# Will this change to a Trainium2 kernel pass its check?

The kernel runs 3 model parts in a row (pe, gru, lumina) on the 8 cores of one Trainium2 chip. It is written with Tile and Bass and kept as a source tree under src/, which a build step joins into one file. The check builds it, runs it in the instruction-level simulator with the race detector on, and compares the outputs with a reference. The source before the change passes.

## The change

~~~diff
--- a/src/common/sems.py
+++ b/src/common/sems.py
@@ -34,8 +34,8 @@
                     bank.append(Sem(tc, f"{engine}_{i}"))
                 assert not hasattr(self, name), name
                 setattr(self, name, bank[i].rebase())
-def close(nc, a, s, done, engines, early=(), dram=(), most=None, late=()):
-    named = [n for _, names in early for n in names]
+def close(nc, a, s, done, engines, early=(), dram=(), most=None, late=(), but=()):
+    named = [n for _, names in early for n in names] + list(but)
     for sem, names in early:
         done[(sem.sem, sem.n)] = a.whole(*names)
     if most:
--- a/src/lumina/mlp.py
+++ b/src/lumina/mlp.py
@@ -8,10 +8,11 @@
 def wires(tc):
     left = tc.alloc_semaphore("hid_left")
     return [Wire(tc, f"hid{m}", left) for m in CHUNKS]
-def hidden(nc, a, t, s, stream, tk, k):
+def hidden(nc, a, t, s, stream, tk, rows, k):
     if k == 0:
         for ticket in tk["lw_gu"]:
             stream.need(nc.tensor, ticket)
+        rows.need(nc.tensor)
     m, u = k // 2, k % 2
     s.sg.wait(nc.tensor, k - 1)
     s.hd.wait(nc.tensor, k - 1)
--- a/src/lumina/proj.py
+++ b/src/lumina/proj.py
@@ -5,9 +5,10 @@
     for odd in range(2):
         last = nc.vector.tensor_copy(t["lrb"][64 * odd : 64 * odd + 64, :, :], t["lrecv"][64:128, odd::2, 1, :])
     s.rb.up(last)
-def project(nc, a, t, s, stream, tk):
+def project(nc, a, t, s, stream, tk, heads):
     for ticket in tk["lw_o"]:
         stream.need(nc.tensor, ticket)
+    heads.need(nc.tensor)
     for i in range(12):
         if i == 8:
             s.rb.wait(nc.tensor, 1)
--- a/src/lumina/sections.py
+++ b/src/lumina/sections.py
@@ -48,28 +48,18 @@
             qkv.store_values(nc, a, t, s, u)
         attention.divide(nc, a, t, s)
         close(nc, a, s, done, "dve act pe", [(s.sd, ["lsend"])], [every])
-def early_rows(tc, a, t, k, stream, tk):
+def project(tc, a, t, k, ins, stream, tk, heads, rows, x):
     nc = tc.nc
-    s = Sems(tc, "le", own="yp fin", pe="pe")
-    done = {}
-    a.used.clear()
-    with tc.tile_critical(name="gru_early_rows", done=done):
-        gru_out.early(nc, a, t, k, s, stream, tk)
-        gru_out.store_early(nc, a, t, s)
-        s.pe.wait(nc.sync, 1)
-        close(nc, a, s, done, "act pe", [(s.yp, ["gyp"])])
-def project(tc, a, t, k, ins, stream, tk, heads):
-    nc = tc.nc
-    s = Sems(tc, "lo", own="ho xs fin", pe="pj fm mp px", act="rl rp mr", dve="rb m4 xt xm st fi fo hs hr m1 pr")
+    s = Sems(tc, "lo", own="ho xs yp fin", pe="pj fm mp px pe", act="rl rp mr", dve="rb m4 xt xm st fi fo hs hr m1 pr")
     done = {}
     a.used.clear()
     with tc.tile_critical(name="lumina_projection", done=done):
         tk["lw_down"] = [load.mlp_down(nc, t, ins, stream, 0)]
-        heads.need(nc.vector, nc.tensor)
+        heads.need(nc.vector)
         proj.pair_up(nc, t, s)
         s.m1.up(nc.vector.memset(t["lone"][:, :], 1.0))
         proj.permutation(nc, t, k, s)
-        proj.project(nc, a, t, s, stream, tk)
+        proj.project(nc, a, t, s, stream, tk, heads)
         proj.add(nc, a, t, s, stream, tk)
         ln.stats(nc, t, s, t["lxm"][:, :])
         ln.mix(nc, a, t, k, s, 2)
@@ -79,18 +69,26 @@
         ln.turn(nc, s, t["lh2_own"][:, :, :], t["lh2"][:, :])
         proj.deal(nc, a, t, s)
         mod.spread_own(nc, a, t, s)
-        warm(nc, a, t, 14, 5)
-        close(nc, a, s, done, "dve pe act", [(s.ho, ["lh2_own"]), (s.xs, ["lxs"])])
+        s.ho.wait(nc.gpsimd, 1)
+        rows.put(nc, t["lh2_all"][:, :, :, :], t["lh2_own"][:, :, :], repeat="R p q i -> S p R q i")
+        s.xs.wait(nc.gpsimd, 1)
+        x.put(nc, t["lx_all"][:, :], t["lxs"][:, :], rearrange="R (S i) f -> S (R i) f")
+        gru_out.early(nc, a, t, k, s, stream, tk)
+        gru_out.store_early(nc, a, t, s)
+        warm(nc, a, t, 6, 5)
+        for wire, names in ((rows, ["lh2_own", "lh2_all"]), (x, ["lxs", "lx_all"])):
+            done[(wire.left, wire.n)] = a.whole(*names)
+        close(nc, a, s, done, "dve pe act", [(s.yp, ["gyp"])], but=["lh2_own", "lh2_all", "lxs", "lx_all"])
 def last(tc, a, t, k, ins, stream, tk, rows, chunks, x):
     nc = tc.nc
     s = Sems(tc, "lm", own="hd y0 y1 fin", pe="pg pd", act="sg", dve="yt")
     done = {}
     a.used.clear()
     with tc.tile_critical(name="lumina_mlp", done=done):
-        rows.need(nc.tensor, nc.sync)
+        rows.need(nc.sync)
         tk["lw_down"].append(load.mlp_down(nc, t, ins, stream, 1))
         for i in mlp.STEPS:
-            mlp.hidden(nc, a, t, s, stream, tk, i)
+            mlp.hidden(nc, a, t, s, stream, tk, rows, i)
             mlp.silu(nc, a, t, s, i)
             mlp.multiply(nc, a, t, s, i)
         for m in mlp.CHUNKS:
--- a/src/schedule.py
+++ b/src/schedule.py
@@ -64,14 +64,10 @@
         tc.no_sync_barrier()
         heads.send(tc, (t["lrecv"][:, :, :, :], t["lsend"][:, :, :, :]), rearrange="R p S n i -> S p R n i")
         tc.no_sync_barrier()
-        sections.early_rows(tc, a, t, k, stream, tk)
         for buf in (y0_g, y0_e):
             pe_out.store(nc, buf, outs[0], pid == 0)
         tc.no_sync_barrier()
-        sections.project(tc, a, t, k, ins, stream, tk, heads)
-        tc.no_sync_barrier()
-        rows2.send(tc, (t["lh2_all"][:, :, :, :], t["lh2_own"][:, :, :]), repeat="R p q i -> S p R q i")
-        x.send(tc, (t["lx_all"][:, :], t["lxs"][:, :]), rearrange="R (S i) f -> S (R i) f")
+        sections.project(tc, a, t, k, ins, stream, tk, heads, rows2, x)
         tc.no_sync_barrier()
         first.send(2, gru_out.sends(t, y1), [y1[:, :]])
     tc.no_sync_barrier()
~~~

## Review

The diff merges early_rows into project, moves the two row exchanges from schedule.py into the critical section, and moves waits of the wires. This read of src/schedule.py asks how the sections, wires and barriers are ordered before the change.

~~~text
$ cat -n src/schedule.py | sed -n '1,80p'
1	from src.common import exchange
2	from src.common.arena import Arena
3	from src.common.consts import Consts
4	from src.common.first import QUIET, to_first
5	from src.common.sems import Sems
6	from src.common.stream import Stream
7	from src.gru import out as gru_out
8	from src.gru import section as gru_section
9	from src.gru.plan import PLAN as GRU_PLAN
10	from src.lumina import attention_true_max as l_true_max
11	from src.lumina import load as l_load
12	from src.lumina import mlp, mod, sections
13	from src.lumina import out as l_out
14	from src.lumina.plan import EARLY as LUMINA_EARLY
15	from src.lumina.plan import PLAN as LUMINA_PLAN
16	from src.pe import attention_true_max, back, front, load, mlp_section
17	from src.pe import out as pe_out
18	from src.pe.plan import PLAN as PE_PLAN
19	def run(tc, ins, outs):
20	    nc = tc.nc
21	    Sems.start()
22	    a = Arena(nc)
23	    k = Consts(tc, a)
24	    t = a.place(PE_PLAN)
25	    a.place(LUMINA_EARLY)
26	    a.place(GRU_PLAN)
27	    a.place(LUMINA_PLAN)
28	    nc.vector.memset(t["ones"][:, :], 1.0)
29	    nc.vector.memset(t["V"][:, :, 64:128], 1.0)
30	    k.early(nc)
31	    k.sums(nc)
32	    tc.no_sync_barrier()
33	    stream = Stream(tc)
34	    rows, heads, rows2, x = (exchange.Wire(tc, n) for n in ("rows", "heads", "rows2", "x"))
35	    chunks = mlp.wires(tc)
36	    def before_mix():
37	        tk = front.section(tc, a, t, k, ins, stream)
38	        tc.no_sync_barrier()
39	        load.own_rows(nc, t, ins)
40	        pid = nc.sync.partition_id()
41	        tc.no_sync_barrier()
42	        attention_true_max.again(tc, a, t, k)
43	        return tk, (pid, nc.scalar.partition_id())
44	    tk, (pid, pid_act) = exchange.scatter(tc, [(t["recv"][:, :, :], t["send"][:, :, :])], body=before_mix)
45	    back.section(tc, a, t, k, ins, stream, tk)
46	    every = mod.gather(tc, t)
47	    mlp_section.section(tc, a, t, k, ins, stream, tk, every)
48	    tc.no_sync_barrier()
49	    (y0_g, y0_e), y1 = pe_out.buffers(nc), gru_out.buffer(nc)
50	    flag = l_true_max.load_flag(nc, t)
51	    tc.no_sync_barrier()
52	    with to_first(tc, [x[:, :] for x in (y0_g, y0_e, y1)], 3, "y") as first:
53	        gru_section.section(tc, a, t, k, ins, stream, tk)
54	        tc.no_sync_barrier()
55	        first.send(0, pe_out.send_g(t, y0_g), [y0_g[:, :]], QUIET)
56	        tc.no_sync_barrier()
57	        rows.send(tc, (t["hn_all"][:, :, :, :], t["hn_own"][:, :, :]), repeat="R p q i -> S p R q i")
58	        tc.no_sync_barrier()
59	        first.send(1, pe_out.send_e(t, y0_e), [y0_e[:, :]])
60	        tc.no_sync_barrier()
61	        sections.attend(tc, a, t, k, ins, stream, tk, every, rows)
62	        l_load.own_mod5(nc, t, every, pid)
63	        l_true_max.again(tc, a, t, k, flag)
64	        tc.no_sync_barrier()
65	        heads.send(tc, (t["lrecv"][:, :, :, :], t["lsend"][:, :, :, :]), rearrange="R p S n i -> S p R n i")
66	        tc.no_sync_barrier()
67	        sections.early_rows(tc, a, t, k, stream, tk)
68	        for buf in (y0_g, y0_e):
69	            pe_out.store(nc, buf, outs[0], pid == 0)
70	        tc.no_sync_barrier()
71	        sections.project(tc, a, t, k, ins, stream, tk, heads)
72	        tc.no_sync_barrier()
73	        rows2.send(tc, (t["lh2_all"][:, :, :, :], t["lh2_own"][:, :, :]), repeat="R p q i -> S p R q i")
74	        x.send(tc, (t["lx_all"][:, :], t["lxs"][:, :]), rearrange="R (S i) f -> S (R i) f")
75	        tc.no_sync_barrier()
76	        first.send(2, gru_out.sends(t, y1), [y1[:, :]])
77	    tc.no_sync_barrier()
78	    l_out.send(tc, t, lambda: sections.last(tc, a, t, k, ins, stream, tk, rows2, chunks, x))
79	    tc.no_sync_barrier()
80	    nc.sync.dma_start(out=outs[1][:, :], in_=y1[:, :], cond=pid == 0, max_dma_last_dim=2048)
~~~

schedule.py lines 67 to 78 showed the order: early_rows, two stores, project, rows2.send, x.send, first.send, then l_out.send with last as body. This read of src/common/sems.py asks how Sems numbers its semaphores, what rebase and close do, and what the named list guards.

~~~text
$ cat -n src/common/sems.py | sed -n '1,75p'
1	ENGINES = {"pe": "tensor", "act": "scalar", "dve": "vector", "pool": "gpsimd"}
2	class Sem:
3	    def __init__(self, tc, name):
4	        self.sem = tc.alloc_semaphore(name)
5	        self.n = self.base = 0
6	        self.seen = {}
7	    def rebase(self):
8	        self.base = self.n
9	        return self
10	    def count(self):
11	        return self.n - self.base
12	    def up(self, inst, by=1):
13	        inst.then_inc(self.sem, by)
14	        self.n += by
15	        return self.count()
16	    def wait(self, engine, value):
17	        key = str(engine.engine)
18	        value += self.base
19	        if value > self.base and value > self.seen.get(key, 0):
20	            engine.wait_ge(self.sem, value)
21	            self.seen[key] = value
22	class Sems:
23	    banks = {}
24	    @classmethod
25	    def start(cls):
26	        cls.banks.clear()
27	    def __init__(self, tc, section, own="", **by_engine):
28	        for name in own.split():
29	            setattr(self, name, Sem(tc, f"{section}_{name}"))
30	        for engine, names in by_engine.items():
31	            bank = self.banks.setdefault(engine, [])
32	            for i, name in enumerate(names.split()):
33	                if i == len(bank):
34	                    bank.append(Sem(tc, f"{engine}_{i}"))
35	                assert not hasattr(self, name), name
36	                setattr(self, name, bank[i].rebase())
37	def close(nc, a, s, done, engines, early=(), dram=(), most=None, late=()):
38	    named = [n for _, names in early for n in names]
39	    for sem, names in early:
40	        done[(sem.sem, sem.n)] = a.whole(*names)
41	    if most:
42	        done[(most.sem, most.n)] = a.touched(*named, *late)
43	    for e in engines.split():
44	        s.fin.up(getattr(nc, ENGINES[e]).drain(fusable=True))
45	    done[(s.fin.sem, s.fin.n)] = (a.whole(*late) if most else a.touched(*named)) + list(dram)
~~~

sems.py lines 30 to 45 showed shared per-engine banks and the done lists. This read of src/lumina/sections.py asks what project and early_rows do before the change.

~~~text
$ cat -n src/lumina/sections.py | sed -n '1,80p'
1	from src.common.sems import Sems, close
2	from src.common.warm import warm
3	from src.gru import out as gru_out
4	from src.lumina import attention, ln, load, mlp, mod, proj, qkv
5	def attend(tc, a, t, k, ins, stream, tk, every, rows):
6	    nc = tc.nc
7	    s = Sems(tc, "la", own="sd fin", pe="pj pv ms st2 po mp", act="q0 lr rs ex ln rc mr", dve="h2 on vs sq qg tt ro gr")
8	    done = {}
9	    a.used.clear()
10	    with tc.tile_critical(name="lumina_attention", done=done):
11	        tk |= load.rows(nc, t, every, stream)
12	        tk["lw_o"] += [load.w_o_rest(nc, t, ins, stream, 0)] + load.w_o(nc, t, ins, stream, range(2, 8))
13	        rows.need(nc.tensor)
14	        for j in range(3):
15	            qkv.project(nc, a, t, s, j)
16	        qkv.means_and_turns(nc, a, t, k, s, (0, 1))
17	        qkv.values(nc, a, t, s, 0)
18	        qkv.means_and_turns(nc, a, t, k, s, (2,))
19	        qkv.values(nc, a, t, s, 1)
20	        for h in range(3):
21	            attention.scores(nc, a, t, s, h)
22	        warm(nc, a, t, 4)
23	        for h in range(3):
24	            attention.weigh(nc, a, t, s, h)
25	        s.gr.wait(nc.tensor, 1)
26	        for i in range(3):
27	            mod.spread_rows(nc, a, t, s, stream, tk, i)
28	        for j in range(3):
29	            qkv.add_bias(nc, a, t, s, j)
30	        qkv.root(nc, a, t, k, s, (0, 1))
31	        qkv.root(nc, a, t, k, s, (2,))
32	        for i in range(2):
33	            attention.exponentials(nc, a, t, s, i)
34	        attention.invert(nc, a, t, s)
35	        for i in range(3):
36	            mod.store_rows(nc, a, t, s, i)
37	        s.gr.up(nc.vector.tensor_copy(t["lgroup"][:, :].rearrange("k (g m) -> k g m", g=4), k.ident32[0:4, 0:4].unsqueeze(2).broadcast_to([4, 4, 32])))
38	        s.on.up(nc.vector.memset(t["lV"][:, :, :], 1.0))
39	        nc.vector.memset(t["lsend"][0:64, :, 1, :], 0.0)
40	        s.on.wait(nc.vector, 1)
41	        rows.need(nc.vector)
42	        qkv.spread(nc, t, s)
43	        for j in range(3):
44	            qkv.scale_square(nc, t, s, j)
45	        qkv.turn(nc, a, t, s, (0, 1))
46	        qkv.turn(nc, a, t, s, (2,))
47	        for u in range(2):
48	            qkv.store_values(nc, a, t, s, u)
49	        attention.divide(nc, a, t, s)
50	        close(nc, a, s, done, "dve act pe", [(s.sd, ["lsend"])], [every])
51	def early_rows(tc, a, t, k, stream, tk):
52	    nc = tc.nc
53	    s = Sems(tc, "le", own="yp fin", pe="pe")
54	    done = {}
55	    a.used.clear()
56	    with tc.tile_critical(name="gru_early_rows", done=done):
57	        gru_out.early(nc, a, t, k, s, stream, tk)
58	        gru_out.store_early(nc, a, t, s)
59	        s.pe.wait(nc.sync, 1)
60	        close(nc, a, s, done, "act pe", [(s.yp, ["gyp"])])
61	def project(tc, a, t, k, ins, stream, tk, heads):
62	    nc = tc.nc
63	    s = Sems(tc, "lo", own="ho xs fin", pe="pj fm mp px", act="rl rp mr", dve="rb m4 xt xm st fi fo hs hr m1 pr")
64	    done = {}
65	    a.used.clear()
66	    with tc.tile_critical(name="lumina_projection", done=done):
67	        tk["lw_down"] = [load.mlp_down(nc, t, ins, stream, 0)]
68	        heads.need(nc.vector, nc.tensor)
69	        proj.pair_up(nc, t, s)
70	        s.m1.up(nc.vector.memset(t["lone"][:, :], 1.0))
71	        proj.permutation(nc, t, k, s)
72	        proj.project(nc, a, t, s, stream, tk)
73	        proj.add(nc, a, t, s, stream, tk)
74	        ln.stats(nc, t, s, t["lxm"][:, :])
75	        ln.mix(nc, a, t, k, s, 2)
76	        ln.unmix(nc, a, t, s, 2)
77	        ln.rstd(nc, t, k, s)
78	        ln.normalize_second(nc, t, s)
79	        ln.turn(nc, s, t["lh2_own"][:, :, :], t["lh2"][:, :])
80	        proj.deal(nc, a, t, s)
~~~

sections.py showed early and deal in two tile_critical sections before the change. This read of src/gru/out.py asks which tiles early and store_early read and write.

~~~text
$ cat -n src/gru/out.py | sed -n '1,70p'
1	from concourse import mybir
2	from src.common.arena import BF
3	from src.gru import config as c
4	ALU = mybir.AluOpType
5	HALVES = ((0, 512), (512, 256))
6	def half(a, n):
7	    return a.bank(7, HALVES[n][1], rows=slice(64 * n, 64 * n + 64))
8	def early(nc, a, t, k, s, stream, tk):
9	    pe = nc.tensor
10	    for ticket in tk["gb_o"]:
11	        stream.need(pe, ticket)
12	    for n, (at, w) in enumerate(HALVES):
13	        pe.matmul(half(a, n), lhsT=k.ident[0:64, 0:64], rhs=t["y_g"][0:64, at : at + w], start=True, stop=False, skip_group_check=True)
14	        pe.matmul(half(a, n), lhsT=t["ones"][0:1, 0:64], rhs=t["gb_o"][:, at : at + w], start=False, stop=False, skip_group_check=True)
15	    for q in range(c.K):
16	        for n, (at, w) in enumerate(HALVES):
17	            last = pe.matmul(half(a, n), lhsT=t["gst"][:, q, 0:64], rhs=t["gw_o"][:, q, at : at + w], start=False, stop=q == c.K - 1, skip_group_check=True)
18	    s.pe.up(last)
19	def store_early(nc, a, t, s):
20	    s.pe.wait(nc.scalar, 1)
21	    for n, (at, w) in enumerate(HALVES):
22	        s.yp.up(nc.scalar.copy(t["gyp"][:, at : at + w], half(a, n)))
23	def last(nc, a, t, s, stream, tk):
24	    for ticket in tk["gw_o"]:
25	        stream.need(nc.tensor, ticket)
26	    s.r.wait(nc.tensor, c.STEPS)
27	    for q in range(c.K):
28	        s.hm.wait(nc.tensor, 2 * c.STEPS + 1 + q // 3)
29	        for g in range(c.FOLD):
30	            last = nc.tensor.matmul(a.bank(0, c.W, rows=slice(32 * g, 32 * g + 32)), lhsT=t["gst"][:, q, 64:96], rhs=t["gw_o"][:, q, c.W * g : c.W * g + c.W], start=q == 0, stop=q == c.K - 1, skip_group_check=True)
31	    s.pl.up(last)
32	def unfold(nc, a, t, s):
33	    s.yl.wait(nc.tensor, 1)
34	    for half in range(2):
35	        last = nc.tensor.matmul(a.bank(3, c.W, at=c.W * half), lhsT=t["gpick"][:, half, :], rhs=t["gy4"][:, :], start=True, stop=True, skip_group_check=True)
36	    s.pu.up(last)
37	def picks(nc, t, k, s):
38	    for half in range(2):
39	        pick = k.ident.rearrange("p (j b i) -> p j b i", j=2, b=2)[:, :, half, :]
40	        s.se.up(nc.vector.tensor_copy(t["gpick"][:, half, :].rearrange("p (d j i) -> p d j i", d=2, j=2), pick.unsqueeze(1).broadcast_to([128, 2, 2, 32])))
41	def store_unfolded(nc, a, t, s):
42	    s.pu.wait(nc.scalar, 1)
43	    s.yu.up(nc.scalar.copy(t["gyl"][:, :], a.bank(3, 2 * c.W)))
44	def residual(nc, t, s, stream, tk):
45	    v = nc.vector
46	    for ticket in tk["gb4"] + tk["gx4"]:
47	        stream.need(v, ticket)
48	    s.rs.up(v.tensor_tensor(out=t["gx4"][:, :], in0=t["gx4"][:, :], in1=t["gb4"][:, :], op=ALU.add))
49	def add_last(nc, a, t, s):
50	    s.pl.wait(nc.vector, 1)
51	    s.rs.wait(nc.vector, 1)
52	    s.yl.up(nc.vector.tensor_tensor(out=t["gy4"][:, :], in0=a.bank(0, c.W), in1=t["gx4"][:, :], op=ALU.add))
53	def buffer(nc):
54	    return nc.dram_tensor("y1_all", [c.STEPS * 128, c.D], BF)
55	def sends(t, buf):
56	    rows = buf[:, :].rearrange("(t r i) f -> r t i f", t=c.STEPS, r=8)
57	    out = [(lambda rank: rows[rank, 0:4], t["gyp"][:, :])]
58	    for g in range(2):
59	        cols = slice(2 * c.W * g, 2 * c.W * g + 2 * c.W)
60	        out.append((lambda rank, cols=cols: rows[rank, 4:6, :, cols], t["gyl"][32 * g : 32 * g + 32, :]))
61	    return out
~~~

gru/out.py lines 8 to 22 showed early reading y_g, ones, gb_o, gst and gw_o and accumulating in PSUM bank 7, and store_early scalar copying to gyp. Open hazards: bank 7 sharing, ho and xs counts against waits of 1. This read of src/lumina/proj.py asks which banks project uses and how often xs rises.

~~~text
$ cat -n src/lumina/proj.py | sed -n '1,70p'
1	from concourse import mybir
2	from src.lumina import config as c
3	ALU = mybir.AluOpType
4	def pair_up(nc, t, s):
5	    for odd in range(2):
6	        last = nc.vector.tensor_copy(t["lrb"][64 * odd : 64 * odd + 64, :, :], t["lrecv"][64:128, odd::2, 1, :])
7	    s.rb.up(last)
8	def project(nc, a, t, s, stream, tk):
9	    for ticket in tk["lw_o"]:
10	        stream.need(nc.tensor, ticket)
11	    for i in range(12):
12	        if i == 8:
13	            s.rb.wait(nc.tensor, 1)
14	        left = t["lrecv"][:, i, 0, :] if i < 8 else t["lrb"][:, i - 8, :]
15	        w = t[("lw_o0", "lw_o1", "lw_ob")[i // 4]][:, i % 4, :]
16	        for g in range(4):
17	            last = nc.tensor.matmul(a.bank(0, c.W, rows=slice(32 * g, 32 * g + 32)), lhsT=left, rhs=w[:, c.W * g : c.W * g + c.W], start=i == 0, stop=i == 11, skip_group_check=True)
18	    s.pj.up(last)
19	def add(nc, a, t, s, stream, tk):
20	    v = nc.vector
21	    s.m4.up(v.tensor_scalar(t["mod4"][:, :], t["mod4"][:, :], 1.0, None, ALU.add))
22	    s.pj.wait(v, 1)
23	    s.xt.up(v.tensor_tensor(out=t["lt32"][:, :], in0=a.bank(0, c.W), in1=t["mod2"][:, :], op=ALU.mult))
24	    s.xt.wait(v, 1)
25	    s.xm.up(v.tensor_tensor(out=t["lxm"][:, :], in0=t["gyl"][:, :], in1=t["lt32"][:, :], op=ALU.add))
26	    s.xm.wait(v, 1)
27	def permutation(nc, t, k, s):
28	    cut = lambda x, pattern: x.rearrange(pattern, g=4, t=2)
29	    s.pr.up(nc.vector.tensor_copy(cut(t["lperm"][:, :], "p (t g i) -> p t g i"), cut(k.ident32[:, :], "p (g t i) -> p t g i")))
30	def deal(nc, a, t, s):
31	    s.pr.wait(nc.tensor, 1)
32	    s.xm.wait(nc.tensor, 1)
33	    s.px.up(nc.tensor.matmul(a.bank(7, c.W), lhsT=t["lperm"][:, :], rhs=t["lxm"][:, :], start=True, stop=True))
34	    s.px.wait(nc.scalar, 1)
35	    s.xs.up(nc.scalar.copy(t["lxs"][:, :], a.bank(7, c.W)))
~~~

proj.py lines 33 to 35 showed deal writing PSUM bank 7 over 128 rows and scalar copying it to lxs with xs as count; early writes bank 7 after it on the same tensor engine. This read of src/lumina/mod.py asks whether spread_own makes the tensor engine wait for a scalar count.

~~~text
$ cat -n src/lumina/mod.py | sed -n '46,75p'
46	    nc.vector.tensor_copy(cut(t["modb"][:, :]), ps[:, 0])
47	    s.mc.up(nc.vector.tensor_scalar(cut(t["scaleT"][:, :]), ps[:, 1], 1.0, None, ALU.add))
48	def spread_rows(nc, a, t, s, stream, tk, i):
49	    for ticket in tk["mod_rows"]:
50	        stream.need(nc.tensor, ticket)
51	    s.mp.up(nc.tensor.matmul(a.bank(5 + i, c.W), lhsT=t["lgroup"][:, :], rhs=t["lmods"][:, i, :], start=True, stop=True))
52	def store_rows(nc, a, t, s, i):
53	    s.mp.wait(nc.scalar, i + 1)
54	    s.mr.up(nc.scalar.copy(t[f"mod{2 + i}"][:, :], a.bank(5 + i, c.W)))
55	def spread_own(nc, a, t, s):
56	    s.m1.wait(nc.tensor, 1)
57	    s.mp.up(nc.tensor.matmul(a.bank(6, c.W), lhsT=t["lone"][:, :], rhs=t["lm5row"][:, :], start=True, stop=True))
58	    s.mp.wait(nc.scalar, s.mp.count())
59	    s.mr.up(nc.scalar.copy(t["lm5"][:, :], a.bank(6, c.W)))
~~~

The bank argument of ln.mix and ln.unmix is 2 in project. This read of src/lumina/ln.py asks which engine runs turn and how often ho rises, and whether the tensor engine waits for anything there.

~~~text
$ cat -n src/lumina/ln.py | sed -n '1,50p'
1	from concourse import mybir
2	from src.common import norm
3	from src.lumina import config as c
4	AF = mybir.ActivationFunctionType
5	ALU = mybir.AluOpType
6	def stats(nc, t, s, x):
7	    v = nc.vector
8	    s.st.up(v.bn_stats(out=t["lraw"][:, 0:6], in_=x))
9	    s.st.wait(v, s.st.count())
10	    s.st.up(v.bn_aggr(out=t["lmv"][:, 0:2], in_=t["lraw"][:, 0:6]))
11	    s.st.wait(v, s.st.count())
12	    s.fi.up(norm.fold_in(nc, t["lmv"][:, 0:2]))
13	def mix(nc, a, t, k, s, bank):
14	    s.fi.wait(nc.tensor, s.fi.count())
15	    s.fm.up(norm.fold_mix(nc, a.bank(bank, 2), k.mix4, t["lmv"][:, 0:2]))
16	def unmix(nc, a, t, s, bank):
17	    s.fm.wait(nc.vector, s.fm.count())
18	    s.fo.up(nc.vector.tensor_copy(t["lmv"][:, 0:2], a.bank(bank, 2)))
19	    s.fo.wait(nc.vector, s.fo.count())
20	    s.fo.up(norm.fold_out(nc, t["lmv"][:, 0:2]))
21	def rstd(nc, t, k, s):
22	    mv = t["lmv"]
23	    s.fo.wait(nc.scalar, s.fo.count())
24	    s.rl.wait(nc.scalar, s.rl.up(nc.scalar.activation(mv[:, 2:3], mv[:, 1:2], AF.Ln, scale=-1.0, bias=k.eps6[:, 0:1])))
25	    s.rp.up(nc.scalar.activation(mv[:, 2:3], mv[:, 2:3], AF.Exp, scale=-0.5))
26	def normalize(nc, t, s, out, x):
27	    s.rp.wait(nc.vector, s.rp.count())
28	    s.hr.up(norm.normalize(nc, out, x, t["lmv"][:, 0:1], t["lmv"][:, 2:3]))
29	def turn(nc, s, out, h):
30	    s.hr.wait(nc.vector, s.hr.count())
31	    s.ho.up(nc.vector.transpose(out, h.rearrange("p (i q) -> p q i", q=out.shape[1])))
32	def normalize_second(nc, t, s):
33	    v = nc.vector
34	    s.hs.up(v.scalar_tensor_tensor(t["lmodh"][:, :], t["lxm"][:, :], t["lmv"][:, 0:1], t["mod4"][:, :], ALU.subtract, ALU.mult))
35	    s.rp.wait(v, s.rp.count())
36	    s.hs.wait(v, 1)
37	    s.hr.up(v.scalar_tensor_tensor(t["lh2"][:, :], t["lmodh"][:, :], t["lmv"][:, 2:3], t["mod3"][:, :], ALU.mult, ALU.add))
~~~

mod.py lines 55 to 59 and ln.py lines 13 to 31 showed tensor waiting on m1 and fi only, and ho rising once in turn. This read of src/common/arena.py asks whether Arena.bank adds an order or tracks tiles, and what whole and touched return.

~~~text
$ cat -n src/common/arena.py | sed -n '1,70p'
1	from concourse import mybir
2	BF = mybir.dt.bfloat16
3	F32 = mybir.dt.float32
4	I32 = mybir.dt.int32
5	SIZE = {BF: 2, F32: 4, I32: 4}
6	REGIONS = {"A": (0, 65536), "B": (65536, 65536), "C": (131072, 16384), "D": (147456, 65344)}
7	TOTAL = 212800
8	BANK = 512
9	class Tensors(dict):
10	    def __init__(self, used):
11	        super().__init__()
12	        self.used = used
13	    def __getitem__(self, name):
14	        self.used.add(name)
15	        return super().__getitem__(name)
16	class Arena:
17	    def __init__(self, nc):
18	        self.nc = nc
19	        base = -(-nc.sbuf_base // 32) * 32
20	        self.slab = nc.alloc_sbuf_tensor("arena_slab", [128, TOTAL], mybir.dt.uint8)
21	        self.base = base
22	        self.pairs = [nc.alloc_psum_tensor(f"banks{2 * i}{2 * i + 1}", [128, 2 * BANK], F32) for i in range(4)]
23	        self.used = set()
24	        self.t = Tensors(self.used)
25	    def place(self, plan):
26	        for name, (region, offset, shape, dtype) in plan.items():
27	            start, room = REGIONS[region]
28	            size = SIZE[dtype]
29	            for n in shape[1:]:
30	                size *= n
31	            assert offset % 32 == 0 and offset + size <= room, (name, offset, size, room)
32	            assert name not in self.t, name
33	            self.t[name] = self.nc.alloc_sbuf_tensor_at(name, list(shape), dtype, offset=self.base + start + offset)
34	        return self.t
35	    def bank(self, i, cols=BANK, rows=slice(0, 128), at=0):
36	        start = BANK * (i % 2) + at
37	        assert start + cols <= 2 * BANK
38	        self.used.add(i // 2)
39	        return self.pairs[i // 2][rows, start : start + cols]
40	    def bank_bf(self, i, cols=2 * BANK, rows=slice(0, 128), at=0):
41	        return self.bank(i, cols // 2, rows, at // 2).bitcast(BF)
42	    def whole(self, *names):
43	        out = []
44	        for n in names:
45	            x = self.pairs[n] if isinstance(n, int) else dict.__getitem__(self.t, n)
46	            out.append(x[tuple(slice(None) for _ in x.shape)])
47	        return out
48	    def touched(self, *but):
49	        names = [n for n in self.used if n not in but]
50	        return self.whole(*sorted(names, key=str))
~~~

arena.py lines 35 to 39 showed bank only marking a PSUM pair as used and slicing it, with no wait. A call between deal and early that could make tensor wait is stream.need; this read of src/common/stream.py asks what it waits on.

~~~text
$ cat -n src/common/stream.py | sed -n '1,60p'
1	DEPTH = {"SP": 14, "Pool": 6, "Activation": 6}
2	class Stream:
3	    def __init__(self, tc):
4	        self.tc = tc
5	        self.rings = {}
6	        self.seen = {}
7	    def load(self, queue, out, in_, **how):
8	        key = str(queue.engine)
9	        name = key.split(".")[-1]
10	        depth = DEPTH[name]
11	        if key not in self.rings:
12	            self.rings[key] = [0, [self.tc.alloc_semaphore(f"load_{name}_{i}") for i in range(depth)]]
13	        ring = self.rings[key]
14	        turn, sem = ring[0] // depth, ring[1][ring[0] % depth]
15	        if turn:
16	            queue.wait_ge(sem, 16 * turn)
17	        queue.dma_start(out=out, in_=in_, **how).then_inc(sem, 16)
18	        ring[0] += 1
19	        return sem, 16 * (turn + 1)
20	    def need(self, engine, ticket):
21	        sem, value = ticket
22	        key = (str(engine.engine), sem.num)
23	        if value > self.seen.get(key, 0):
24	            engine.wait_ge(sem, value)
25	            self.seen[key] = value
~~~

stream.py lines 12 to 25 showed need waiting only on load semaphores, which DMA transfers raise, and skipping tickets already seen; no scalar count is among them. No line so far orders the scalar read of bank 7 before the tensor write of early. This grep asks where docs describes tile_critical, its done argument and waits inside it.

~~~text
$ grep -rnE tile_critical docs/trainium-docs/programming-models/02-tile.md
(library or docs, not printed)
~~~

02-tile.md line 118 says that a tile_critical body is raw Bass and that Tile does not order its instructions among themselves by waits. Still open: the moved rows wait in last. This read of src/lumina/mlp.py asks where it stands relative to the lh2_all reads.

~~~text
$ cat -n src/lumina/mlp.py | sed -n '1,65p'
1	from concourse import mybir
2	from src.common.exchange import Wire
3	from src.lumina import config as c
4	AF = mybir.ActivationFunctionType
5	ALU = mybir.AluOpType
6	CHUNKS, STEPS = range(4), range(8)
7	OUT, HALF = 384, 192
8	def wires(tc):
9	    left = tc.alloc_semaphore("hid_left")
10	    return [Wire(tc, f"hid{m}", left) for m in CHUNKS]
11	def hidden(nc, a, t, s, stream, tk, k):
12	    if k == 0:
13	        for ticket in tk["lw_gu"]:
14	            stream.need(nc.tensor, ticket)
15	    m, u = k // 2, k % 2
16	    s.sg.wait(nc.tensor, k - 1)
17	    s.hd.wait(nc.tensor, k - 1)
18	    for i, name in enumerate(("lw_gate", "lw_up")):
19	        out = a.bank(2 * (k % 2) + i, 128).rearrange("p (s i) -> p s i", s=8)
20	        for ch in range(c.K):
21	            last = nc.tensor.matmul(out, lhsT=t[name][:, ch, m::4], rhs=t["lh2_all"][:, :, ch, 16 * u : 16 * u + 16], start=ch == 0, stop=ch == c.K - 1)
22	        s.pg.up(last)
23	def silu(nc, a, t, s, k):
24	    s.pg.wait(nc.scalar, 2 * k + 1)
25	    s.sg.up(nc.scalar.activation(t["lsg"][:, k, :], a.bank(2 * (k % 2), 128), AF.Silu))
26	def multiply(nc, a, t, s, k):
27	    m, u = k // 2, k % 2
28	    s.sg.wait(nc.vector, k + 1)
29	    s.pg.wait(nc.vector, 2 * k + 2)
30	    four = lambda x: x.unsqueeze(1).broadcast_to([128, 4, 128])
31	    s.hd.up(nc.vector.tensor_tensor(out=t["lhid"][:, m, 4 * u : 4 * u + 4, :], in0=four(a.bank(2 * (k % 2) + 1, 128)), in1=four(t["lsg"][:, k, :]), op=ALU.mult))
32	def send(nc, t, s, wire, m):
33	    s.hd.wait(nc.gpsimd, 2 * m + 2)
34	    wire.put(nc, t["lhid_all"][:, m, :, :], t["lhid"][:, m, :, :], rearrange="R p S f -> S p R f")
35	def down(nc, a, t, s, stream, tk, wire, m):
36	    for ticket in tk["lw_down"]:
37	        stream.need(nc.tensor, ticket)
38	    wire.need(nc.tensor)
39	    for h in range(2):
40	        for r in range(8):
41	            last = nc.tensor.matmul(a.bank(4 + h, HALF), lhsT=t["lhid_all"][:, m, r, :], rhs=t["lw_down"][:, 4 * r + m, HALF * h : HALF * h + HALF], start=m + r == 0, stop=m + r == 10)
42	        if m == 3:
43	            s.pd.up(last)
44	def finish(nc, a, t, s, x):
45	    v = nc.vector
46	    x.need(v)
47	    for h in range(2):
48	        cols = slice(HALF * h, HALF * h + HALF)
49	        s.pd.wait(v, h + 1)
50	        s.yt.wait(v, s.yt.up(v.tensor_tensor(out=t["lyt"][:, cols], in0=a.bank(4 + h, HALF), in1=t["lm5"][:, cols], op=ALU.mult)))
51	        (s.y0, s.y1)[h].up(v.tensor_tensor(out=t[f"ly{h}"][:, :], in0=t["lx_all"][:, cols], in1=t["lyt"][:, cols], op=ALU.add))
~~~

mlp.py line 21 showed the lh2_all read, and the diff puts the moved rows wait ahead of it in hidden. Unclosed remains bank 7: is the unordered tensor write against the scalar read reported?

## Verdict

1. The change moves gru_out.early, store_early and both puts into project, and drops the section edge between early_rows and project.
2. Before, the matmuls of early in bank 7 and those of deal lay in two tile_critical sections; both close calls listed the touched PSUM pairs, so Tile ordered them at the edge.
3. Now deal (proj.py 33) writes bank 7, scalar copies it to lxs (line 35), and early (gru/out.py 13) writes bank 7 on tensor again. Rows 0 to 63 and columns 0 to 383 are shared with its first matmul.
4. Between them tensor runs spread_own, which waits on m1 (mod.py 56), a vector count raised near the start, and stream.need, which waits on load counts. No tensor wait on xs or mr was found there; the xs wait added is on gpsimd. Between the section's own instructions Tile adds no waits (02-tile.md 118), and bank adds none (arena.py 35 to 39).
5. Closed: ho and xs rise once each (ln.py 31, proj.py 35) and gpsimd waits for 1. The rows wait precedes the lh2_all matmuls (mlp.py 11 to 21).
6. The scalar read and the tensor write are unordered in one bank: a data race.

Forecast: data race.

## The check

~~~text
tile_stack_pe_gru_lumina.py: 49 modules, 2282 lines
E   concourse.bass_interp.WorkerRaceCondition: Worker process crashed during simulation: 1 (exit code 1), 2 (exit code 1), 3 (exit code 1), 4 (exit code 1), 5 (exit code 1), 6 (exit code 1), 7 (exit code 1), 8 (exit code 1)
E   Worker 1 raised bass_rust.PsumBankConflict: PSUM bank conflict (core 0): PE WRITE(banks67) and the earlier Activation READ(banks67) both use PSUM bank 7, partitions 0-31, and nothing orders them: the earlier instruction is Activation instruction #170 and engine PE is only synchronized with Activation instructions through #167. Two engines may not access one 2048-byte PSUM bank within the same 32-partition quadrant at the same time, reads included and whether or not their bytes overlap (here partitions 0-127 on Activation and 0-63 on PE): the bank is one single-ported RAM per partition and the hardware does not arbitrate. On trn2 the NEFF runs to completion and NRT reports TRAINIUM_NC_ERROR_TYPE_PSUM_COLLISION (NRT_EXEC_COMPLETED_WITH_ERR, code 1004), a colliding read can return corrupted data and a colliding Activation or DVE write is mostly dropped; measured for every pairing of a PE write, an Activation read or write and a DVE read or write in one block, clean across quadrants and across banks. Order the two with a semaphore wait, or put them on different banks. (neuron-cc's sc
E   Prior Instruction I-4741 : ACT TensorCopy wait:S[la_fin]>=3 out=[dt.float32@timed_kernel/lxs_232_set:[[384, 128], [1, 384]]] in=[dt.float32@banks67_set+512:[[1024, 128], [1, 384]]]  update:S[lo_xs]++1 layer=timed_kernel
E   Current Instruction I-4750 :  PE Matmult wait:S[g_yg]>=2 out=[dt.float32@banks67_set+512:[[1024, 64], [1, 512]]] in=[dt.bfloat16@timed_kernel/y_g_168_set:[[1024, 64], [1, 512]], dt.bfloat16@timed_kernel/cst_94_set:[[384, 64], [1, 64]]] start_tensor_calc=True stop_tensor_calc=False tile_size=(64, 64) tile_position=(0, 0)  layer=timed_kernel
E   Prior READ AP: PhysicalAccessPattern(ap=[[1024, 128], [1, 384]], offset=512, dtype=dt.float32, dynamic_ap_info=None, memref='banks67', memsetref='banks67_set', shape_register=None, bass_ap=None)
E   Current WRITE AP: PhysicalAccessPattern(ap=[[1024, 64], [1, 512]], offset=512, dtype=dt.float32, dynamic_ap_info=None, memref='banks67', memsetref='banks67_set', shape_register=None, bass_ap=None)
E   Prior Instruction Traceback:
E     File "test_sim_stack_pe_gru_lumina.py", line 1161, in test_tile_stack_pe_gru_lumina
E       _rtest()
E     File "test_sim_stack_pe_gru_lumina.py", line 867, in test_tile_stack_pe_gru_lumina
E       _ret = tile_stack_pe_gru_lumina_kernel(tc, ins, outs)
E     File "src/main.py:8, in tile_stack_pe_gru_lumina_kernel
E       schedule__run(tc, ins, outs)
E     File "src/schedule.py:70, in schedule__run
E       lumina_sections__project(tc, a, t, k, ins, stream, tk, heads, rows2, x)
E     File "src/lumina/sections.py:70, in lumina_sections__project
E       lumina_proj__deal(nc, a, t, s)
E     File "src/lumina/proj.py:36, in lumina_proj__deal
E       s.xs.up(nc.scalar.copy(t["lxs"][:, :], a.bank(7, lumina_config__W)))
E   Current Instruction Traceback:
E     File "test_sim_stack_pe_gru_lumina.py", line 1161, in test_tile_stack_pe_gru_lumina
E       _rtest()
E     File "test_sim_stack_pe_gru_lumina.py", line 867, in test_tile_stack_pe_gru_lumina
E       _ret = tile_stack_pe_gru_lumina_kernel(tc, ins, outs)
E     File "src/main.py:8, in tile_stack_pe_gru_lumina_kernel
E       schedule__run(tc, ins, outs)
E     File "src/schedule.py:70, in schedule__run
E       lumina_sections__project(tc, a, t, k, ins, stream, tk, heads, rows2, x)
E     File "src/lumina/sections.py:76, in lumina_sections__project
E       gru_out__early(nc, a, t, k, s, stream, tk)
E     File "src/gru/out.py:13, in gru_out__early
E       pe.matmul(gru_out__half(a, n), lhsT=k.ident[0:64, 0:64], rhs=t["y_g"][0:64, at : at + w], start=True, stop=False, skip_group_check=True)
E   (The other workers' errors are in this exception's `raised`, and on stderr.)
1 failed
~~~

## Finding the cause

The check answered the open question: it reports PsumBankConflict in bank 7, with the scalar copy of deal as earlier read and the first matmul of early as later write. Does a tensor wait on xs before early cure it, and does the run then reach the comparison?

The message names a PE write of banks67 by src/gru/out.py line 13 (early) and an earlier Activation read by the copy in deal, both in PSUM bank 7, partitions 0-31. In project, deal multiplies lperm and lxm into bank 7 and scalar copies it to lxs, raising xs. Tensor then issues spread_own in bank 6 and early in bank 7; its waits after deal's matmul are on m1, on any load not yet seen and, at the first matmul of early, on g_yg; none of these follows the scalar copy, and the added xs wait is on gpsimd. The matmul can so overwrite the bank while it is being copied. The change set this off by moving early from its own tile_critical section, where the section edge ordered bank 7, into project behind deal, where Tile adds no wait between that copy and that matmul.

~~~diff
--- a/src/lumina/sections.py
+++ b/src/lumina/sections.py
@@ -73,6 +73,7 @@
         rows.put(nc, t["lh2_all"][:, :, :, :], t["lh2_own"][:, :, :], repeat="R p q i -> S p R q i")
         s.xs.wait(nc.gpsimd, 1)
         x.put(nc, t["lx_all"][:, :], t["lxs"][:, :], rearrange="R (S i) f -> S (R i) f")
+        s.xs.wait(nc.tensor, 1)
         gru_out.early(nc, a, t, k, s, stream, tk)
         gru_out.store_early(nc, a, t, s)
         warm(nc, a, t, 6, 5)
~~~

The tensor wait on xs orders the scalar copy of bank 7 before the first matmul of early, so the PsumBankConflict should go. xs rises once in project, on the scalar copy, which waits for px; deal's matmul raises px on tensor ahead of the new wait, so the wait is met and no cycle arises. The check likely passes.

~~~text
tile_stack_pe_gru_lumina.py: 49 modules, 2283 lines
Relative error of output 0 in the simulator: 3.136e-03
Relative error of output 1 in the simulator: 4.228e-03
Relative error of output 2 in the simulator: 4.836e-03
1 passed
~~~

## Why

In the changed project section, deal (src/lumina/proj.py) multiplies into PSUM bank 7 and scalar copies the bank to lxs, raising xs. The moved early (src/gru/out.py) then writes bank 7 on tensor. Between deal's matmul and that write, tensor had no wait that followed the copy; the xs wait added by the change stood on gpsimd. The check reported PsumBankConflict between this Activation read and this PE write. With one line added, s.xs.wait(nc.tensor, 1) ahead of early, the check passed, which isolates the missing order as the cause.

In these runs, bank 7 shared by early and deal passed with the two in separate tile_critical sections whose done lists named the bank's pair, and in one section with the tensor wait on xs, but failed in one section without that wait.

Read before the verdict: src/schedule.py:1-80, src/common/sems.py:1-75, src/lumina/sections.py:1-80, src/gru/out.py:1-70, src/lumina/proj.py:1-70, src/lumina/mod.py:46-75, src/lumina/ln.py:1-50, src/common/arena.py:1-70, src/common/stream.py:1-60, src/lumina/mlp.py:1-65.
